# Will this change to a Trainium2 kernel pass its check?

The kernel runs 3 model parts in a row (opt350, modernb, gemma1b) on the 8 cores of one Trainium2 chip. It is written with Tile and Bass and kept as a source tree under src/, which a build step joins into one file. The check builds it, runs it in the instruction-level simulator with the race detector on, and compares the outputs with a reference. The source before the change passes.

## The change

~~~diff
--- a/src/common/arena.py
+++ b/src/common/arena.py
@@ -17,7 +17,7 @@
 class Arena:
     def __init__(self, nc):
         self.nc = nc
-        self.placed = {}
+        self.placed, self.bytes, self.exposed = {}, {}, []
         self.duos = [nc.alloc_psum_tensor(f"duo{i}", [128, 1024], F32) for i in range(4)]
     def place(self, name, span, at, shape, dtype=BF):
         first, room = SPANS[span]
@@ -27,7 +27,15 @@
         assert at % 32 == 0 and at + size <= room, (name, at, size, room)
         t = self.nc.alloc_sbuf_tensor_at(name, list(shape), dtype, offset=first + at)
         self.placed[name] = t
+        self.bytes[t.name] = (first + at, first + at + size)
         return t
+    def expose(self, *tensors):
+        self.exposed += [self.bytes[t.name] for t in tensors]
+    def private(self, t):
+        if t.name not in self.bytes:
+            return True
+        lo, hi = self.bytes[t.name]
+        return all(hi <= a or b <= lo for a, b in self.exposed)
     def tensors(self):
         return [*self.placed.values(), *self.duos]
 
--- a/src/common/section.py
+++ b/src/common/section.py
@@ -8,7 +8,10 @@
     def close(self, tensors):
         self.closer.eng.wait_ge(*self.closer.last()).then_inc(self.cx.fin, 1)
         self.count += 1
-        self.done[(self.cx.fin, self.count)] = [t[:] for t in tensors]
+        return self.set(self.count, tensors)
+    def set(self, count, tensors):
+        self.done[(self.cx.fin, count)] = [t[:] for t in tensors]
+        return count
     def free(self, marks, *tensors):
         self.closer.see(*marks)
         self.close(tensors)
@@ -19,12 +22,15 @@
     before = {i.name for i in nc.all_instructions()}
     state = Open(cx, closer)
     with cx.tc.tile_critical(name=name, done=state.done):
+        entered = state.close([])
         yield state
         for lane in cx.lanes:
             if lane is not closer and lane.n:
                 closer.see(lane.last())
         seen = names_in(i for i in nc.all_instructions() if i.name not in before)
         early = {ap.tensor.name for aps in state.done.values() for ap in aps}
-        state.close([t for t in cx.mem.tensors() if t.name in seen - early])
+        late = [t for t in cx.mem.tensors() if t.name in seen - early]
+        state.set(entered, [t for t in late if cx.mem.private(t)])
+        state.close([t for t in late if not cx.mem.private(t)])
     cx.in_order()
 
--- a/src/gemma1b/plan.py
+++ b/src/gemma1b/plan.py
@@ -68,6 +68,7 @@
     t.y2T = small("y2T", [128, KT, TOK], bf)
     t.y2 = small("y2", [TOK, D], bf)
     assert at <= 26176, at
+    m.expose(t.rows, t.x2, t.x2all, t.part_out, t.parts, t.y2)
     return t
 def cache(cx, name, s, tile):
     return (tile, cx.ins[f"gemma1b_{name}_past"][s, 0, :, :].rearrange("(p b) e -> p b e", b=BLK))
--- a/src/modernb/plan.py
+++ b/src/modernb/plan.py
@@ -56,6 +56,7 @@
     t.y1T = m.place("m_y1T", "act", 2560, [128, KT, 16])
     t.rows = m.place("m_rows", "act", 29728, [16, D])
     t.yT = m.place("m_yT", "act", 29152, [128, KT, OWN])
+    m.expose(*t.kv, t.first, t.last, t.mine, t.rows, t.y1)
     return t
 def rows(cx, t, names):
     return {n: (getattr(t, n)[:], cx.ins[f"modernb_w_{n[1:]}"][:, :].rearrange("(j p) n -> p j n", p=128)) for n in names}
--- a/src/opt350/plan.py
+++ b/src/opt350/plan.py
@@ -39,6 +39,7 @@
     t.part_in = [[m.place(f"o_part_in{h}{d}", "act", 23552 + 768 * (3 * h + d), [128, 4, OWN]) for d in range(3)]
                  for h in (0, 1)]
     t.tmp = m.place("o_tmp", "act", 3584, [OWN, D], F32)
+    m.expose(t.mixT, t.heads, t.x1T, t.x1P, t.y0, *t.part_out[0], *t.part_out[1], *t.part_in[0], *t.part_in[1])
     return t
 def qkv_loads(cx, t):
     ins = cx.ins
--- a/src/schedule.py
+++ b/src/schedule.py
@@ -26,6 +26,7 @@
     t, m, g = opt_plan.place(cx), modernb_plan.place(cx), gemma_plan.place(cx)
     y0_in = cx.mem.place("y0_in", "west", 0, [96, 7, 1024])
     y1_in = cx.mem.place("y1_in", "west", 0, [48, 7, 768])
+    cx.mem.expose(y0_in, y1_in)
     acc = cx.duos[3]
     flat = lambda x: x[:, :, :].rearrange("p a c -> p (a c)")
     with exchange.alltoall(cx, t.heads[:], t.mixT[:], "R p (S c) -> S p R c"):
~~~

## Review

The diff rewrites the critical-section helper in src/common/section.py so that tiles judged private are listed under a count reached at entry. This look opens that file from its first line: what do closer, see, free and in_order do, and where is the done table consumed?

~~~text
$ cat -n src/common/section.py | sed -n '1,60p'
1	from contextlib import contextmanager
2	def names_in(instructions):
3	    aps = [getattr(a, "bass_ap", None) for i in instructions for a in (*i.ins, *i.outs)]
4	    return {ap.tensor.name for ap in aps if ap is not None}
5	class Open:
6	    def __init__(self, cx, closer):
7	        self.cx, self.closer, self.done, self.count = cx, closer, {}, 0
8	    def close(self, tensors):
9	        self.closer.eng.wait_ge(*self.closer.last()).then_inc(self.cx.fin, 1)
10	        self.count += 1
11	        self.done[(self.cx.fin, self.count)] = [t[:] for t in tensors]
12	    def free(self, marks, *tensors):
13	        self.closer.see(*marks)
14	        self.close(tensors)
15	@contextmanager
16	def section(cx, name, closer=None):
17	    nc, closer = cx.nc, closer or cx.pool
18	    cx.in_order()
19	    before = {i.name for i in nc.all_instructions()}
20	    state = Open(cx, closer)
21	    with cx.tc.tile_critical(name=name, done=state.done):
22	        yield state
23	        for lane in cx.lanes:
24	            if lane is not closer and lane.n:
25	                closer.see(lane.last())
26	        seen = names_in(i for i in nc.all_instructions() if i.name not in before)
27	        early = {ap.tensor.name for aps in state.done.values() for ap in aps}
28	        state.close([t for t in cx.mem.tensors() if t.name in seen - early])
29	    cx.in_order()
~~~

section.close waits on closer.last(), increments cx.fin and records tensors under the count; old lines placed the arena tensors that the section's instructions name, and that were not freed early, under the final count. in_order, lanes and last lie elsewhere. From these names: where are section, fin, in_order, last and free defined and used over src/?

~~~text
$ grep -rnE 'section\(|\bfin\b|in_order|def last|def see|\.free\(|\.close\(|lane\.n\b|class Lane|ahead' src
src/opt350/layer.py:4:from src.common.ahead import warm
src/opt350/layer.py:34:    with section(cx, "opt350_project"):
src/opt350/layer.py:44:    with section(cx, "opt350_up_own", cx.sp):
src/opt350/layer.py:48:    with section(cx, "opt350_peers") as body:
src/opt350/layer.py:53:        body.free([t.up_free], t.wup)
src/opt350/layer.py:55:    with section(cx, "opt350_peers_rest"):
src/opt350/layer.py:59:    with section(cx, "opt350_down_own") as body:
src/opt350/layer.py:64:        body.free([t.down_free], t.wdown)
src/gemma1b/layer.py:4:from src.common.ahead import load_table
src/gemma1b/layer.py:18:    with section(cx, "gemma1b_projections"):
src/gemma1b/layer.py:22:    with section(cx, "gemma1b_keys0", cx.sp):
src/gemma1b/layer.py:25:    with section(cx, "gemma1b_loads"):
src/gemma1b/layer.py:34:    with section(cx, "gemma1b_keys1"):
src/gemma1b/layer.py:39:    with section(cx, "gemma1b_attention"):
src/gemma1b/layer.py:55:    with section(cx, "gemma1b_mlp"):
src/gemma1b/layer.py:61:def last(cx, g):
src/gemma1b/layer.py:62:    with section(cx, "gemma1b_finish"):
src/modernb/layer.py:4:from src.common.ahead import load_table
src/modernb/layer.py:18:    with section(cx, "modernb_constants", cx.sp):
src/modernb/layer.py:25:    with section(cx, "modernb_slots"):
src/modernb/layer.py:30:    with section(cx, "modernb_keys"):
src/modernb/layer.py:37:    with section(cx, "modernb_queries", cx.sp):
src/modernb/layer.py:41:    with section(cx, "modernb_windows", cx.sp):
src/modernb/layer.py:47:    with section(cx, "modernb_attention") as body:
src/modernb/layer.py:58:        body.free([m.heads_free], m.wo)
src/modernb/layer.py:60:    with section(cx, "modernb_mlp") as body:
src/modernb/layer.py:63:        body.free([m.up_free], m.wgate, m.wup)
src/modernb/layer.py:66:    with section(cx, "modernb_out"):
src/schedule.py:32:        with section(cx, "opt350_heads"):
src/common/section.py:9:        self.closer.eng.wait_ge(*self.closer.last()).then_inc(self.cx.fin, 1)
src/common/section.py:11:        self.done[(self.cx.fin, self.count)] = [t[:] for t in tensors]
src/common/section.py:14:        self.close(tensors)
src/common/section.py:16:def section(cx, name, closer=None):
src/common/section.py:18:    cx.in_order()
src/common/section.py:24:            if lane is not closer and lane.n:
src/common/section.py:28:        state.close([t for t in cx.mem.tensors() if t.name in seen - early])
src/common/section.py:29:    cx.in_order()
src/common/core.py:15:        self.fin = tc.alloc_semaphore("fin")
src/common/core.py:24:    def in_order(self):
src/common/lanes.py:1:class Lane:
(51 lines in all)
~~~

The grep lists the section sites and puts in_order and fin in src/common/core.py and Lane in src/common/lanes.py. This look reads core.py: what does in_order order, is fin cleared or shared between sections, and where are the lanes made?

~~~text
$ cat -n src/common/core.py | sed -n '1,60p'
1	from src.common.arena import Arena
2	from src.common.lanes import Lane
3	from src.common.rings import DuoRing
4	from src.common.stream import Stream
5	class Core:
6	    def __init__(self, tc, ins, outs):
7	        nc = tc.nc
8	        self.tc, self.nc, self.ins, self.outs = tc, nc, ins, outs
9	        self.pe = Lane(tc, nc.tensor, "pe")
10	        self.act = Lane(tc, nc.scalar, "act")
11	        self.dve = Lane(tc, nc.vector, "dve")
12	        self.pool = Lane(tc, nc.gpsimd, "pool")
13	        self.sp = Lane(tc, nc.sync, "sp")
14	        self.lanes = (self.pe, self.act, self.dve, self.pool, self.sp)
15	        self.fin = tc.alloc_semaphore("fin")
16	        self.mem = Arena(nc)
17	        self.duos = self.mem.duos
18	        self.stream = Stream(tc, self.sp)
19	        self.ring = DuoRing(self.duos[:3])
20	        self.marks = {}
21	        self.vec_sem = [tc.alloc_semaphore("vec_sp"), tc.alloc_semaphore("vec_act")]
22	        self.own_sem = tc.alloc_semaphore("own")
23	        self.turn_sem = tc.alloc_semaphore("turn")
24	    def in_order(self):
25	        self.tc.no_sync_barrier()
26	    def read_pids(self, *lanes):
27	        for lane in lanes:
28	            lane.pid = lane.eng.partition_id()
~~~

The same grep shows class Lane at src/common/lanes.py line 1, and Open.close calls its last(), while free and section call its see(). This look reads that file: what does last() return when a lane has issued nothing, which the new entry close could meet?

~~~text
$ cat -n src/common/lanes.py | sed -n '1,60p'
1	class Lane:
2	    def __init__(self, tc, engine, name):
3	        self.eng = engine
4	        self.sem = tc.alloc_semaphore(name)
5	        self.n = 0
6	        self.seen = {}
7	    def tick(self, inst):
8	        inst.then_inc(self.sem, 1)
9	        self.n += 1
10	        return (self.sem, self.n)
11	    def last(self):
12	        return (self.sem, self.n)
13	    def see(self, *marks):
14	        for mark in marks:
15	            if isinstance(mark, list):
16	                self.see(*mark)
17	                continue
18	            sem, count = mark
19	            if count > self.seen.get(sem.num, 0):
20	                self.eng.wait_ge(sem, count)
21	                self.seen[sem.num] = count
22	    def do(self, inst):
23	        mark = self.tick(inst)
24	        self.see(mark)
25	        return mark
~~~

core.py makes in_order a no_sync_barrier; lanes.py gives last() as a plain semaphore and count pair, n starting at 0. The two reads left open how Tile uses done counts. Where does the library define tile_critical, no_sync_barrier and the done argument?

~~~text
$ grep -rnE 'tile_critical|no_sync_barrier|\bdone\b' lib/concourse
(library or docs, not printed)
~~~

The diff calls expose in src/schedule.py beside y0_in, y1_in and acc, which is cx.duos[3], a PSUM tensor that Arena.bytes never holds. Which tiles does this file touch outside any section, and is acc among them?

~~~text
$ cat -n src/schedule.py | sed -n '1,80p'
1	from types import SimpleNamespace
2	from src.common import exchange
3	from src.common.arena import F32
4	from src.common.consts import build_consts32, place_consts
5	from src.common.core import Core
6	from src.common.section import section
7	from src.gemma1b import layer as gemma
8	from src.gemma1b import plan as gemma_plan
9	from src.modernb import layer as modernb
10	from src.modernb import plan as modernb_plan
11	from src.opt350 import layer as opt
12	from src.opt350 import plan as opt_plan
13	def store(cx, out, own, slots, rows, lo, hi):
14	    nc = cx.nc
15	    nc.sync.dma_start(out=out[lo:hi, :], in_=own[lo:hi, :])
16	    theirs = out[rows:8 * rows, :].rearrange("(r p) f -> p r f", p=rows)[lo:hi]
17	    nc.sync.dma_start(out=theirs, in_=slots[lo:hi], cond=cx.sp.pid == 0)
18	def to_zero_rows(cx, slots, src, lo, hi, long=False):
19	    return exchange.to_zero(cx, [slots[lo:hi, r, :] for r in range(7)], src[lo:hi, :], long=long)
20	def run(tc, ins, outs):
21	    nc = tc.nc
22	    cx = Core(tc, ins, outs)
23	    cx.side = SimpleNamespace(duo=cx.duos[3], credit=[])
24	    cx.stat = cx.mem.place("stat", "const", 7168, [128, 64], F32)
25	    place_consts(cx)
26	    t, m, g = opt_plan.place(cx), modernb_plan.place(cx), gemma_plan.place(cx)
27	    y0_in = cx.mem.place("y0_in", "west", 0, [96, 7, 1024])
28	    y1_in = cx.mem.place("y1_in", "west", 0, [48, 7, 768])
29	    acc = cx.duos[3]
30	    flat = lambda x: x[:, :, :].rearrange("p a c -> p (a c)")
31	    with exchange.alltoall(cx, t.heads[:], t.mixT[:], "R p (S c) -> S p R c"):
32	        with section(cx, "opt350_heads"):
33	            opt.begin(cx, t)
34	            modernb.begin(cx, m)
35	            build_consts32(cx)
36	            opt.heads(cx, t)
37	    tokens = [[flat(t.x1P[:, d, 4 * h:4 * h + 4, :]) for d in range(3)] for h in (0, 1)]
38	    with exchange.four(cx, tokens[0] + tokens[1]) as peers:
39	        modernb.constants(cx, m, lambda: opt.open_project(cx, t))
40	        opt.project(cx, t, lambda: modernb.weights(cx, m, 1, [t.heads_in]))
41	        for h in (0, 1):
42	            peers.send(tokens[h], [flat(t.x1T[:, 4 * h:4 * h + 4, :])] * 3, h == 1)
43	    with exchange.four(cx, [flat(x) for half in t.part_in for x in half]) as peers:
44	        opt.up_own(cx, t)
45	        opt.peers(cx, t, lambda: (modernb.weights(cx, m, 2, [t.started]), gemma.key_weights(cx, g, t)))
46	        peers.send([flat(x) for x in t.part_in[0]], [flat(x) for x in t.part_out[0]], False)
47	        opt.peers_rest(cx, t)
48	        peers.send([flat(x) for x in t.part_in[1]], [flat(x) for x in t.part_out[1]], True)
49	        modernb.slots(cx, m)
50	    pieces = lambda x: [flat(x[:, 6 * h:6 * h + 6, :]) for h in (0, 1)]
51	    links = {-2: ([flat(m.kv[0])], [flat(m.last)]), -1: (pieces(m.kv[1]), pieces(m.mine)),
52	             1: (pieces(m.kv[2]), pieces(m.mine)), 2: ([flat(m.kv[3])], [flat(m.first)])}
53	    with exchange.neighbours(cx, links):
54	        opt.down_own(cx, t)
55	        gemma.first_weights(cx, g, t)
56	        modernb.keys(cx, m, t.y0, t.y0_marks, lambda: opt.rest(cx, t))
57	    with to_zero_rows(cx, y0_in, t.y0, 0, 48):
58	        modernb.queries(cx, m)
59	        gemma.turn_first(cx, g, t)
60	        modernb.windows(cx, m, acc)
61	    modernb.attention(cx, m, acc)
62	    gemma.attention_weights(cx, g, m)
63	    store(cx, outs[0], t.y0, y0_in, 96, 0, 48)
64	    with exchange.alltoall(cx, g.rows[:], m.rows[:], "R (S t) c -> S (R t) c"):
65	        modernb.feed(cx, m, acc)
66	    with to_zero_rows(cx, y1_in, m.y1, 0, 48):
67	        modernb.out(cx, m, acc)
68	        gemma.turn_second(cx, g)
69	    x2 = g.x2[:].rearrange("p j c -> p (j c)")
70	    with exchange.gather(cx, g.x2all[:].rearrange("p r j c -> p r (j c)"), x2, "R p c -> S p R c"):
71	        gemma.attention(cx, g, m)
72	    store(cx, outs[1], m.y1, y1_in, 48, 0, 48)
73	    with exchange.to_zero(cx, [g.parts[:, r, :] for r in range(7)], g.part_out[:]):
74	        gemma.feed(cx, g)
75	    with to_zero_rows(cx, y0_in, t.y0, 48, 96, long=True):
76	        pass
77	    store(cx, outs[0], t.y0, y0_in, 96, 48, 96)
78	    gemma.last(cx, g)
79	    nc.sync.dma_start(out=outs[2][:, :], in_=g.y2[:])
~~~

tile_rust.pyi line 849 holds tile_critical; schedule.py lines 31 to 79 pass tiles through exchange, and tiles and outs through store, with acc handed on as an argument. The earlier grep shows load_table imported by modernb/layer.py. Which tiles does that layer touch outside a section, where the entry count would release private ones?

~~~text
$ cat -n src/modernb/layer.py | sed -n '1,70p'
1	from concourse import mybir
2	from src.common.consts import N_FIRST, N_ROWS, turn_vectors
3	from src.common.section import section
4	from src.common.ahead import load_table
5	from src.modernb import bands, mlp, plan, qkv, scores, window
6	from src.modernb.enter import enter
7	from src.modernb.mix import mix
8	from src.modernb.probs import close_probs, open_probs
9	from src.modernb.project import add_heads, open_sum, second_norm
10	Gelu = mybir.ActivationFunctionType.Gelu_apprx_tanh
11	def begin(cx, m):
12	    m.w.update(cx.stream.run(plan.loads(cx, m, 0)))
13	    m.edge = cx.mem.place("m_edge", "act", 30 * 1024, [128, 512])
14	    m.tables = bands.load_turns(cx, m)
15	    m.built = bands.build(cx, m, m.edge)
16	    cx.dve.tick(cx.dve.eng.memset(m.v[:, :, :, 64:65], 1.0))
17	def constants(cx, m, first):
18	    with section(cx, "modernb_constants", cx.sp):
19	        first()
20	        cx.read_pids(cx.act)
21	        r, duo = cx.ring.take(cx.pe)
22	        cx.ring.give(r, bands.finish(cx, m, m.edge, m.built, m.tables, duo))
23	        cx.marks["vcols"] = turn_vectors(cx, cx.later_vec, cx.side.duo, N_FIRST, N_ROWS)
24	def slots(cx, m):
25	    with section(cx, "modernb_slots"):
26	        bands.clear_slots(cx, m)
27	def weights(cx, m, batch, after):
28	    m.w.update(cx.stream.run(plan.loads(cx, m, batch), after=after))
29	def keys(cx, m, y0, ready, meanwhile):
30	    with section(cx, "modernb_keys"):
31	        r, duo = cx.ring.take(cx.pe)
32	        mark = enter(cx, m, y0, ready, duo)
33	        cx.ring.give(r, mark, m.xT_mark)
34	        meanwhile()
35	        qkv.keys_values(cx, m, m.w, [mark], [])
36	def queries(cx, m):
37	    with section(cx, "modernb_queries", cx.sp):
38	        cx.read_pids(cx.sp)
39	        m.q_mark = qkv.queries(cx, m, m.w)
40	def windows(cx, m, acc):
41	    with section(cx, "modernb_windows", cx.sp):
42	        m.pad = cx.pool.tick(cx.pool.eng.memset(m.pT[:, 1152:1216], 0.0))
43	        m.opened = scores.open_scores(cx, m, [])
44	        open_sum(cx, m, acc, [])
45	        m.kv_free = [window.cut(cx, cx.dve, m, 0, 6), window.cut(cx, cx.act, m, 6, 6)]
46	def attention(cx, m, acc):
47	    with section(cx, "modernb_attention") as body:
48	        scores.close_scores(cx, m, m.opened, [m.kv_free[0], m.q_mark])
49	        scores.lower(cx, m)
50	        v = window.values(cx, m, [m.kv_free[1]])
51	        probs = open_probs(cx, m, [])
52	        aug = scores.shift(cx, m)
53	        p = close_probs(cx, m, probs, aug)
54	        load_table(cx, Gelu)
55	        mixT = mix(cx, m, [*p, *v, m.pad])
56	        m.heads_free = add_heads(cx, m, m.w, acc, [mixT])
57	        m.h2_mark = second_norm(cx, m, acc, m.heads_free)
58	        body.free([m.heads_free], m.wo)
59	def feed(cx, m, acc):
60	    with section(cx, "modernb_mlp") as body:
61	        hid = mlp.gate_up(cx, m, m.w, [m.h2_mark])
62	        m.up_free = cx.pe.last()
63	        body.free([m.up_free], m.wgate, m.wup)
64	        mlp.down(cx, m, m.w, acc, hid)
65	def out(cx, m, acc):
66	    with section(cx, "modernb_out"):
67	        mlp.turn_out(cx, m, [mlp.keep(cx, m, acc)])
~~~

The layer imports load_table and opt350/layer.py imports warm, both from src.common.ahead, as the earlier grep printed. What is in that module, in full, and which tile or bank do warm and load_table read or write?

~~~text
$ grep -rnE . src/common/ahead.py
1:def warm(cx, n, duo=None):
2:    pe = cx.pe
3:    pe.see(cx.marks["ones"])
4:    duo = duo or cx.ring.take(pe)[1]
5:    rhs = cx.ones[:].unsqueeze(1).to_broadcast([128, 4, 128])
6:    for _ in range(n):
7:        last = pe.eng.matmul(duo[:, 0:512], lhsT=cx.ones[:], rhs=rhs, start=True, stop=True)
8:    return pe.tick(last)
9:def load_table(cx, function):
10:    act = cx.act
11:    act.see(cx.marks["ones"])
12:    act.tick(act.eng.activation(cx.spare[0:1, 0:1], cx.ones[0:1, 0:1], function))
~~~

ahead.py lines 1 to 8 show warm writing a PSUM duo, after seeing only marks["ones"] when that duo is handed in; modernb/layer.py line 23 lets turn_vectors use cx.side.duo in section modernb_constants, closed by sp. Whether other layers touch tiles outside sections stays open. Which duo does opt350/layer.py pass to warm, and behind which waits?

~~~text
$ cat -n src/opt350/layer.py | sed -n '1,72p'
1	from src.common.consts import FIRST_VECTORS, LATER_VECTORS, build_consts, load_vectors
2	from src.common.section import section
3	from src.common.stream import FULL
4	from src.common.ahead import warm
5	from src.opt350 import plan
6	from src.opt350.attention import attention
7	from src.opt350.config import OWN
8	from src.opt350.causal import build_masks
9	from src.opt350.ffn import add_peers, down, down_turned, hidden, own_base
10	from src.opt350.project import first_norm, open_projection, out_projection
11	from src.opt350.second_norm import rest as norm_rest
12	from src.opt350.second_norm import second_norm
13	def begin(cx, t):
14	    cx.read_pids(cx.dve)
15	    t.loaded = cx.stream.run(plan.qkv_loads(cx, t))
16	    cx.stream.limit, cx.stream.size = FULL
17	    t.w = cx.stream.run({**plan.small_loads(cx, t), **plan.out_load(cx, t), **plan.up_loads(cx, t, 0, 1)})
18	    cx.later_vec = load_vectors(cx, cx.sp, LATER_VECTORS)
19	    t.w.update(cx.stream.run({**plan.up_loads(cx, t, 1, 2), **plan.down_loads(cx, t)}))
20	    build_consts(cx)
21	    t.masks = build_masks(cx, t)
22	    t.w["xown"] = plan.load_own(cx, t)
23	    t.vec = load_vectors(cx, cx.act, FIRST_VECTORS)
24	    dve = cx.dve
25	    dve.tick(dve.eng.memset(t.shift[:], 0.0))
26	    t.ones = dve.tick(dve.eng.memset(t.v[:, :, :, 64:65], 1.0))
27	def heads(cx, t):
28	    warm(cx, 10)
29	    attention(cx, t)
30	def open_project(cx, t):
31	    t.open = cx.ring.take(cx.pe)
32	    open_projection(cx, t, t.w, t.open[1])
33	def project(cx, t, loads):
34	    with section(cx, "opt350_project"):
35	        r, acc = t.open
36	        marks = out_projection(cx, t, t.w, acc)
37	        loads()
38	        warm(cx, 6, cx.side.duo)
39	        s, duo = cx.ring.take(cx.pe)
40	        t.x1 = first_norm(cx, t, acc, marks, duo)
41	        cx.ring.give(r, t.scaled[0], t.scaled[1])
42	        cx.ring.give(s, *t.x1)
43	def up_own(cx, t):
44	    with section(cx, "opt350_up_own", cx.sp):
45	        cx.pe.see(*t.x1)
46	        t.hid_own = hidden(cx, t, t.w, t.x1T[:], 0, 1, [])
47	def peers(cx, t, loads):
48	    with section(cx, "opt350_peers") as body:
49	        t.hid_peers = hidden(cx, t, t.w, t.x1P[:].rearrange("p d j c -> p j d c"), 1, 3, [])
50	        t.up_free = cx.pe.last()
51	        down_turned(cx, t, t.w, 0, t.hid_peers)
52	        loads()
53	        body.free([t.up_free], t.wup)
54	def peers_rest(cx, t):
55	    with section(cx, "opt350_peers_rest"):
56	        down_turned(cx, t, t.w, 1, t.hid_peers)
57	def down_own(cx, t):
58	    acc = cx.duos[3]
59	    with section(cx, "opt350_down_own") as body:
60	        own_base(cx, t, acc, t.w)
61	        down(cx, t, t.w, acc, t.hid_own)
62	        marks = add_peers(cx, t, acc)
63	        t.down_free = cx.pe.last()
64	        body.free([t.down_free], t.wdown)
65	        warm(cx, 24)
66	        second_norm(cx, t, acc, marks)
67	def rest(cx, t):
68	    norm_rest(cx, t)
~~~

modernb/layer.py lines 2 and 23 import turn_vectors from src/common/consts.py and hand it cx.side.duo, the bank that schedule.py line 23 sets to duos[3]. Which engines write and read that bank in turn_vectors, and which mark does it return?

~~~text
$ cat -n src/common/consts.py | sed -n '20,80p'
20	    return pool.tick(pool.eng.affine_select(
21	        t[0:rows, 0:cols], t[0:rows, 0:cols], pattern=[[-step, cols]], compare_op=ALU.not_equal,
22	        fill=1.0, base=-first, channel_multiplier=1))
23	def build_consts(cx):
24	    pool = cx.pool
25	    cx.marks["ident"] = diagonal(cx, cx.ident, 128, 128)
26	    cx.marks["ones"] = pool.tick(pool.eng.memset(cx.ones[:], 1.0))
27	    pool.tick(pool.eng.memset(cx.mhalf[:], -0.5))
28	    cx.marks["odd"] = diagonal(cx, cx.odd, 96, 48, step=2, first=1)
29	def build_consts32(cx):
30	    pool = cx.pool
31	    cx.marks["ident32"] = diagonal(cx, cx.ident32, 128, 128)
32	    cx.marks["ones32"] = pool.tick(pool.eng.memset(cx.ones32[:], 1.0))
33	def numbered(*sizes):
34	    out, first = [], 0
35	    for name, n in sizes:
36	        out.append((name, first, n))
37	        first += n
38	    return out
39	VECTORS = numbered(
40	    ("opt350_b_q", 1), ("opt350_b_k", 1), ("opt350_b_v", 1), ("opt350_g_a", 8), ("opt350_b_a", 8), ("opt350_b_up", 8),
41	    ("modernb_g_a", 6), ("modernb_g_m", 6),
42	    ("gemma1b_g_a", 9), ("gemma1b_g_a2", 9), ("gemma1b_g_m", 9), ("gemma1b_g_m2", 9),
43	    ("gemma1b_g_qn", 2), ("gemma1b_g_kn", 2), ("gemma1b_cos", 1), ("gemma1b_sin", 1),
44	)
45	FIRST_VECTORS, LATER_VECTORS = VECTORS[:6], VECTORS[6:]
46	N_FIRST, N_ROWS = LATER_VECTORS[0][1], VECTORS[-1][1] + VECTORS[-1][2]
47	ROW = {name: (first, n) for name, first, n in VECTORS}
48	def column(cx, name, i=0):
49	    first, n = ROW[name]
50	    assert i < n
51	    return cx.vcols[:, first + i:first + i + 1]
52	def columns(cx, name):
53	    first, n = ROW[name]
54	    return cx.vcols[:, first:first + n]
55	def load_vectors(cx, lane, vectors):
56	    sem = cx.vec_sem[lane is cx.act]
57	    for name, first, n in vectors:
58	        src = cx.ins[name]
59	        flat = src[:, :].flatten() if len(src.shape) == 2 else src[:]
60	        lane.eng.dma_start(out=cx.vrows[first:first + n, :], in_=flat.rearrange("(r f) -> r f", f=128)).then_inc(sem, 16)
61	    return (sem, 16 * len(vectors))
62	def turn_vectors(cx, loaded, duo, first, end):
63	    pe, dve = cx.pe, cx.dve
64	    pe.see(loaded, cx.marks["ident"])
65	    bank = duo[:, 0:64].bitcast(BF)[:, 0:end]
66	    full = pe.tick(pe.eng.transpose(bank, cx.vrows[0:end, :], cx.ident[0:end, 0:end]))
67	    dve.see(full)
68	    return dve.tick(dve.eng.tensor_copy(cx.vcols[:, first:end], bank[:, first:end]))
~~~

consts.py lines 65 to 68 show PE transposing into the side duo and DVE copying out, the DVE mark stored as marks["vcols"]; opt350/layer.py line 38 warms that bank after out_projection. That function is imported from src.opt350.project. Does PE in out_projection wait on any DVE mark taken after that copy?

~~~text
$ cat -n src/opt350/project.py | sed -n '1,60p'
1	from src.common.consts import column
2	from src.common.norm import Stats, row_stats, scale_rows
3	from src.common.turn import affine_out, turn_rows
4	from src.opt350.config import EPS, KT, OWN
5	def add_row(cx, t, acc, i, ready):
6	    pe = cx.pe
7	    pe.see(*ready)
8	    for n in (0, 1):
9	        cut = slice(n * 512, (n + 1) * 512)
10	        pe.eng.matmul(acc[0:OWN, cut], lhsT=cx.ones[OWN:OWN + 1, 0:OWN], rhs=t.gm[OWN:OWN + 1, i, cut], start=True, stop=False)
11	def open_projection(cx, t, w, acc):
12	    pe = cx.pe
13	    add_row(cx, t, acc, 0, [w["rows0"], cx.marks["ones"]])
14	    pe.see(w["xown"])
15	    for n in (0, 1):
16	        cut = slice(n * 512, (n + 1) * 512)
17	        pe.eng.matmul(acc[0:OWN, cut], lhsT=cx.ident[0:OWN, 0:OWN], rhs=t.xown[:, cut], start=False, stop=False)
18	def out_projection(cx, t, w, acc):
19	    pe = cx.pe
20	    pe.see(w["wo"])
21	    marks = []
22	    for n in (0, 1):
23	        cut = slice(n * 512, (n + 1) * 512)
24	        for s in range(KT):
25	            last = pe.eng.matmul(acc[0:OWN, cut], lhsT=t.heads[:, s, :], rhs=t.wo[:, s, cut], start=False, stop=s == KT - 1)
26	            if n == s == 0:
27	                t.heads_in = pe.tick(last)
28	        marks.append(pe.tick(last))
29	    return marks
30	def first_norm(cx, t, acc, marks, duo):
31	    st = Stats(cx.stat, OWN, 2)
32	    halves = [acc[0:OWN, 0:512], acc[0:OWN, 512:1024]]
33	    rstd, off = row_stats(cx, st, list(zip(halves, marks)), EPS)
34	    a = scale_rows(cx.act, cx, t.xn[:, 0:512], halves[0], st, [off])
35	    b = scale_rows(cx.dve, cx, t.xn[:, 512:1024], halves[1], st, [rstd])
36	    out, t.scaled = [], (a, b)
37	    for lane, first, n, at in ((cx.dve, 0, 5, 0), (cx.act, 5, 3, 512)):
38	        bank = duo[:, at:at + n * OWN]
39	        full = turn_rows(cx, bank, lambda j: t.xn[:, (first + j) * 128:(first + j + 1) * 128], n, OWN,
40	                         cx.ident[0:OWN, 0:OWN], [a, b])
41	        lane.see(full)
42	        for j in range(n):
43	            gain, bias = column(cx, "opt350_g_a", first + j), column(cx, "opt350_b_a", first + j)
44	            out.append(affine_out(lane, cx, t.x1T[:, first + j, :], bank[:, j * OWN:(j + 1) * OWN], gain, bias))
45	    return out
~~~

The grep in lib/concourse put tile_critical at tile_rust.pyi line 849 and no_sync_barrier at line 824. Every section reuses fin with counts from zero, and sections name pool or sp as closer. How does Tile read the done counts, and what does no_sync_barrier make engines wait for?

~~~text
$ cat -n lib/concourse/tile_rust.pyi | sed -n '812,888p'
(library or docs, not printed)
~~~

out_projection at src/opt350/project.py lines 18 to 29 waits on no DVE mark, only w["wo"]; the tile_rust.pyi comment on no_sync_barrier speaks of an order without waits, while the done counting stayed unshown. Still open are fin's two closers and Tile's entry gating. Does the run report the side duo reuse as an unordered access?

## Verdict

1. The change adds an entry close to each section and lists private tiles that the section's instructions name, and that were not freed early, under that first fin count. Arena.bytes is filled in place, while duos come from alloc_psum_tensor, so private returns True for the duos.
2. Before, section.py lines 23 to 28 listed such tiles under the last count, after the closer had seen the other lanes. A later section touching a duo therefore waited for DVE too. The entry count does not carry that order, so it has to come from elsewhere, such as lane marks; in_order is a no_sync_barrier, without waits between engines.
3. Heaviest risk: in modernb_constants, turn_vectors (consts.py lines 62 to 68) has PE transpose into cx.side.duo, duos[3], bf16 columns 0 to 80, and DVE copy columns 27 to 80 out. Its mark goes to marks["vcols"].
4. In opt350_project, layer.py line 38 calls warm on the same duo. ahead.py line 7 has PE write columns 0 to 511 after seeing only marks["ones"]. out_projection sees only w["wo"]. No read line makes PE wait for marks["vcols"], so the overwrite and the DVE read are likely unordered.
5. Exchange tiles in schedule.py match exposed names, t.heads among them, but its arrival does not show that the copy ended.
6. Open: fin is shared by sp and pool closers, and the lines read do not show how Tile counts it, so a semaphore race is possible. Also open is whether another exposed tile's overlap delays the whole section. Both weigh less than the bank reuse.

Forecast: data race.

## The check

~~~text
tile_stack_opt350_modernb_gemma1b.py: 50 modules, 2087 lines
E   concourse.bass_interp.WorkerRaceCondition: Worker process crashed during simulation: 1 (exit code 1), 2 (exit code 1), 3 (exit code 1), 4 (exit code 1), 5 (exit code 1), 6 (exit code 1), 7 (exit code 1), 8 (exit code 1)
E   Worker 1 raised bass_rust.PsumBankConflict: PSUM bank conflict (core 0): PE WRITE(duo3) and the earlier DVE READ(duo3) both use PSUM bank 6, partitions 0-31, and nothing orders them: the earlier instruction is DVE instruction #41 and engine PE is only synchronized with DVE instructions through #37. Two engines may not access one 2048-byte PSUM bank within the same 32-partition quadrant at the same time, reads included and whether or not their bytes overlap (here partitions 0-127 on DVE and 0-127 on PE): the bank is one single-ported RAM per partition and the hardware does not arbitrate. On trn2 the NEFF runs to completion and NRT reports TRAINIUM_NC_ERROR_TYPE_PSUM_COLLISION (NRT_EXEC_COMPLETED_WITH_ERR, code 1004), a colliding read can return corrupted data and a colliding Activation or DVE write is mostly dropped; measured for every pairing of a PE write, an Activation read or write and a DVE read or write in one block, clean across quadrants and across banks. Order the two with a semaphore wait, or put them on different banks. (neuron-cc's scheduler fences such pairs, in a pas
E   Prior Instruction I-958 : DVE TensorCopy wait:S[pe]>=49 out=[dt.float32@timed_kernel/vcols_101_set+27:[[128, 128], [1, 54]]] in=[dt.bfloat16@duo3_set+27:[[2048, 128], [1, 54]]]  update:S[dve]++1 layer=timed_kernel
E   Current Instruction I-999 :  PE Matmult out=[dt.float32@duo3_set:[[1024, 128], [1, 512]]] in=[dt.bfloat16@timed_kernel/ones_96_set:[[128, 128], [0, 4], [1, 128]], dt.bfloat16@timed_kernel/ones_96_set:[[128, 128], [1, 128]]] start_tensor_calc=True stop_tensor_calc=True tile_size=(128, 128) tile_position=(0, 0)  layer=timed_kernel
E   Prior READ AP: PhysicalAccessPattern(ap=[[2048, 128], [1, 54]], offset=27, dtype=dt.bfloat16, dynamic_ap_info=None, memref='duo3', memsetref='duo3_set', shape_register=None, bass_ap=None)
E   Current WRITE AP: PhysicalAccessPattern(ap=[[1024, 128], [1, 512]], offset=0, dtype=dt.float32, dynamic_ap_info=None, memref='duo3', memsetref='duo3_set', shape_register=None, bass_ap=None)
E   Prior Instruction Traceback:
E     File "test_sim_stack_opt350_modernb_gemma1b.py", line 1161, in test_tile_stack_opt350_modernb_gemma1b
E       _rtest()
E     File "test_sim_stack_opt350_modernb_gemma1b.py", line 867, in test_tile_stack_opt350_modernb_gemma1b
E       _ret = tile_stack_opt350_modernb_gemma1b_kernel(tc, ins, outs)
E     File "src/main.py:8, in tile_stack_opt350_modernb_gemma1b_kernel
E       schedule__run(tc, ins, outs)
E     File "src/schedule.py:40, in schedule__run
E       modernb_layer__constants(cx, m, lambda: opt350_layer__open_project(cx, t))
E     File "src/modernb/layer.py:23, in modernb_layer__constants
E       cx.marks["vcols"] = common_consts__turn_vectors(cx, cx.later_vec, cx.side.duo, common_consts__N_FIRST, common_consts__N_ROWS)
E     File "src/common/consts.py:68, in common_consts__turn_vectors
E       return dve.tick(dve.eng.tensor_copy(cx.vcols[:, first:end], bank[:, first:end]))
E   Current Instruction Traceback:
E     File "test_sim_stack_opt350_modernb_gemma1b.py", line 1161, in test_tile_stack_opt350_modernb_gemma1b
E       _rtest()
E     File "test_sim_stack_opt350_modernb_gemma1b.py", line 867, in test_tile_stack_opt350_modernb_gemma1b
E       _ret = tile_stack_opt350_modernb_gemma1b_kernel(tc, ins, outs)
E     File "src/main.py:8, in tile_stack_opt350_modernb_gemma1b_kernel
E       schedule__run(tc, ins, outs)
E     File "src/schedule.py:41, in schedule__run
E       opt350_layer__project(cx, t, lambda: modernb_layer__weights(cx, m, 1, [t.heads_in]))
E     File "src/opt350/layer.py:38, in opt350_layer__project
E       common_ahead__warm(cx, 6, cx.side.duo)
E     File "src/common/ahead.py:7, in common_ahead__warm
E       last = pe.eng.matmul(duo[:, 0:512], lhsT=cx.ones[:], rhs=rhs, start=True, stop=True)
E   (The other workers' errors are in this exception's `raised`, and on stderr.)
1 failed
~~~

## Finding the cause

The run named the bank reuse: PE warm at ahead.py line 7 overwrites duo3 while DVE #41, the copy at consts.py line 68, is seen by PE only through #37. Which other places in src/ use the side duo, its credit, warm or marks["vcols"]?

~~~text
$ grep -rnE 'cx\.side|side\.|vcols|warm\(|duos\[3\]' src
src/opt350/layer.py:28:    warm(cx, 10)
src/opt350/layer.py:38:        warm(cx, 6, cx.side.duo)
src/opt350/layer.py:58:    acc = cx.duos[3]
src/opt350/layer.py:65:        warm(cx, 24)
src/opt350/attention.py:9:    acc = (cx.duos[3][:, 512:1024], cx.duos[3][:, 0:512])
src/opt350/attention.py:11:    cx.marks["vcols"] = turn_vectors(cx, t.vec, cx.side.duo, 0, N_FIRST)
src/opt350/attention.py:12:    cx.side.credit = [cx.marks["vcols"]]
src/opt350/scores.py:43:    pe, act, side = cx.pe, cx.act, cx.side
src/opt350/scores.py:44:    pe.see(t.low[i], *side.credit)
src/opt350/scores.py:45:    bank = as_bf16(side.duo)[:, 0:128]
src/opt350/scores.py:48:    side.credit = [t.augmented[i]]
src/opt350/qkv.py:33:        lane.see(pe.tick(last), cx.marks["vcols"])
src/gemma1b/cache.py:46:    dve.tick(dve.eng.tensor_scalar_add(t.gain[:].rearrange("p n j -> p (n j)"), cx.vcols[:, at:at + 36], 1.0))
src/modernb/layer.py:23:        cx.marks["vcols"] = turn_vectors(cx, cx.later_vec, cx.side.duo, N_FIRST, N_ROWS)
src/schedule.py:23:    cx.side = SimpleNamespace(duo=cx.duos[3], credit=[])
src/schedule.py:30:    acc = cx.duos[3]
src/common/consts.py:13:    cx.vcols = m.place("vcols", "const", 1920, [128, 128], F32)
src/common/consts.py:51:    return cx.vcols[:, first + i:first + i + 1]
src/common/consts.py:54:    return cx.vcols[:, first:first + n]
src/common/consts.py:68:    return dve.tick(dve.eng.tensor_copy(cx.vcols[:, first:end], bank[:, first:end]))
src/common/ahead.py:1:def warm(cx, n, duo=None):
~~~

The grep showed marks["vcols"] set at opt350/attention.py line 11 and again at modernb/layer.py line 23, and a lane seeing that entry at opt350/qkv.py line 33, while warm at opt350/layer.py line 38 takes the side duo without it. Does a PE wait on that mark before warm cure the conflict, and does anything else then appear?

The message names PsumBankConflict on core 0: the PE matmul of warm (src/common/ahead.py line 7, reached from src/opt350/layer.py line 38) writes duo3 bank 6 while the DVE copy of turn_vectors (src/common/consts.py line 68, DVE #41) reads it, and PE has seen DVE only through #37. In modernb_constants the copy is ticked into marks["vcols"]; in opt350_project, ahead of the warm matmuls, PE sees w["wo"] and marks["ones"], not that mark. The old section close listed duo3 under the last count, after sp had seen DVE, so the later section waited. The line state.set(entered, [t for t in late if cx.mem.private(t)]) now lists duo3 under the entry count, since private returns True for a tensor absent from Arena.bytes, and that wait is gone.

~~~diff
--- a/src/opt350/layer.py
+++ b/src/opt350/layer.py
@@ -35,6 +35,7 @@
         r, acc = t.open
         marks = out_projection(cx, t, t.w, acc)
         loads()
+        cx.pe.see(cx.marks["vcols"])
         warm(cx, 6, cx.side.duo)
         s, duo = cx.ring.take(cx.pe)
         t.x1 = first_norm(cx, t, acc, marks, duo)
~~~

The wait puts the DVE copy ahead of the warm matmuls, so this bank conflict should disappear. The wait cannot likely block, because the copy depends on earlier PE work. The check likely passes, unless another private tile also lost its order at a later section.

~~~text
tile_stack_opt350_modernb_gemma1b.py: 50 modules, 2088 lines
Relative error of output 0 in the simulator: 3.932e-03
Relative error of output 1 in the simulator: 6.187e-03
Relative error of output 2 in the simulator: 8.921e-03
1 passed
~~~

## Why

The changed src/common/section.py lists a private tile that a section's instructions name under fin's entry count, unless freed early; private in src/common/arena.py returns True for duo3, since only place fills Arena.bytes. In modernb_constants DVE copies vectors out of duo3 (src/common/consts.py line 68); in opt350_project warm (src/common/ahead.py line 7) has PE write it. The run reported PsumBankConflict on bank 6: the copy was DVE #41, and PE was synchronized with DVE only through #37. With cx.pe.see(cx.marks["vcols"]) before that warm and the rest of the change kept, the check passed. No run moved duo3 alone back to the last count.

In these runs, warm's write to duo3 after DVE's copy held with duo3 listed under the section's last count or with a PE wait on the copy's mark, and failed with neither.

Read before the verdict: src/common/section.py:1-60, src/common/core.py:1-60, src/common/lanes.py:1-60, src/schedule.py:1-80, src/modernb/layer.py:1-70, src/opt350/layer.py:1-72, src/common/consts.py:20-80, src/opt350/project.py:1-60, lib/concourse/tile_rust.pyi:812-888.
